# Will this change to a Trainium2 kernel pass its check?

The kernel runs 3 model parts in a row (dcn, ernie, nllbd) on the 8 cores of one Trainium2 chip. It is written with Tile and Bass and kept as a source tree under src/, which a build step joins into one file. The check builds it, runs it in the instruction-level simulator with the race detector on, and compares the outputs with a reference. The source before the change passes.

## The change

~~~diff
--- a/src/nllbd/memory.py
+++ b/src/nllbd/memory.py
@@ -4,12 +4,13 @@
 BF16 = mybir.dt.bfloat16
 def run(k, turned, banks):
     nc, n, t = k.nc, k.stream.get("nllbd.mem"), k.new("nllbd.mem.t")
-    for i in range(c.KT):
-        pt = k.arena.bank(turned[i % 2], (128, c.MEM_TILES, 128), BF16, name="turn")
-        for j in range(c.MEM_TILES):
-            nc.tensor.transpose(pt[:, j, :], n[:, j, i :: c.KT], k.ident[:])
-        (nc.scalar.copy if i % 2 else nc.vector.tensor_copy)(t[:, i, :], pt[:].rearrange("p t n -> p (t n)"))
-        if i == c.KT - 1:
+    for i in range(0, c.KT, 2):
+        pt = k.arena.bank(turned[i // 2 % 2], (128, 2, c.MEM_TILES, 128), BF16, name="turn")
+        for b in range(2):
+            for j in range(c.MEM_TILES):
+                nc.tensor.transpose(pt[:, b, j, :], n[:, j, i + b :: c.KT], k.ident[:])
+        nc.scalar.copy(t[:, i : i + 2, :], pt[:].rearrange("p b t n -> p b (t n)"))
+        if i == c.KT - 2:
             k.stream.release("nllbd.mem")
         yield
     proj.heads(k, proj.small(k, "ck"), t, "b_ck", k.new("nllbd.ck")[:], banks[0])
--- a/src/nllbd/plan.py
+++ b/src/nllbd/plan.py
@@ -11,13 +11,13 @@
 SMALL = {"memory": ("ck", "cv"), "small": ("q", "k", "v", "o", "cq", "co")}
 MEM, RUN = "dcn.d3", "nllbd.run"
 BUFFERS = [
-    ("nllbd.vec.raw", (6, 1664), BF16, "dcn.load", MEM),
+    ("nllbd.vec.raw", (6, 1664), BF16, "dcn.load", "ernie.qkv"),
     ("nllbd.vec.cols", (128, ROWS), F32, "dcn.load", RUN),
     ("nllbd.rows", (1, len(BIAS_ROWS), 128), BF16, "dcn.load", RUN),
-    ("nllbd.tq", (c.POS, 1), F32, "dcn.load", MEM),
-    ("nllbd.tk", (c.POS, c.POS), F32, "dcn.load", MEM),
+    ("nllbd.tq", (c.POS, 1), F32, "dcn.load", "ernie.qkv"),
+    ("nllbd.tk", (c.POS, c.POS), F32, "dcn.load", "ernie.qkv"),
     ("nllbd.mask", (c.POS, c.POS), BF16, "dcn.load", RUN),
-    ("nllbd.mem.t", (128, c.KT, c.MEM), BF16, MEM, "ernie.qkv"),
+    ("nllbd.mem.t", (128, c.KT, c.MEM), BF16, MEM, "early.attn"),
     ("nllbd.ck", (128, c.MEM), BF16, MEM, RUN),
     ("nllbd.cv", (128, c.MEM_TILES, c.OWN), BF16, MEM, RUN),
     ("nllbd.take", WIDE, BF16, "dcn.load", RUN),
--- a/src/schedule.py
+++ b/src/schedule.py
@@ -69,6 +69,8 @@
         qkv.own(k)
         dcn_out.send(k, [0, 1, 2])
         qkv.peer(k)
+        k.nllbd_vec.cast(5)
+        nllbd_tables.mask(k)
         steps(k.memory, 1)
         work = other_work(k, late)
         fill = lambda gap: [work[step]() for step in FILL.get(gap, ())]
@@ -97,11 +99,10 @@
             next(work, None)
 def first_layer(k, me, other):
     nc = k.nc
-    warm.spin(k, 7, 36)
+    warm.spin(k, 7, 24)
     load.turn(k, 0)
     load.turn(k, 1)
-    k.dcn_vec.cast(6)
-    both(cross.Layer(k, 0, [0, 1]))
+    both(cross.Layer(k, 0, [0, 1]), lambda: k.dcn_vec.cast(6))
     d1 = deep.First(k, [2, 3, 4, 5])
     d1.part(0)
     d1.part(1)
@@ -130,20 +131,18 @@
         second.relu(bank, h2, "d2")
     norm.variance(k, 3)
     deep.share(k, "d3", h2, [6, 7])
+    norm.finish(k)
     third = deep.Own(k, "d3", h2, [0, 1, 2, 3], 1, "d3", "n")
     for m in range(dcn_config.KT):
         third.product(m)
-    k.nllbd_vec.cast(5)
-    nllbd_tables.mask(k)
-    k.memory = memory.run(k, [4, 5], [2, 3])
-    steps(k.memory, 8)
-    norm.finish(k)
     for m in range(dcn_config.KT):
         third.close(m)
-    warm.spin(k, 7, 30)
     norm.output(k, third.acc)
-def both(layer):
+    k.memory = memory.run(k, [6, 7], [2, 3])
+    steps(k.memory, 4)
+def both(layer, between=lambda: None):
     layer.part(0)
+    between()
     layer.part(1)
     layer.finish()
 def other_work(k, part):
~~~

## Review

The diff moves the memory turn, the vector cast and the mask in src/schedule.py and changes lifetimes in src/nllbd/plan.py. Starting from the schedule hunks: in which order do the phases, banks and steps stand around the moved calls?

~~~text
$ cat -n src/schedule.py | sed -n '1,80p'
1	from contextlib import ExitStack
2	from concourse import mybir
3	from src.common import consts, norms, warm
4	from src.common.arena import Arena
5	from src.common.exchange import Exchange
6	from src.common.kernel import Kernel
7	from src.common.pipeline import Pipes
8	from src.common.spmd import Core
9	from src.common.stream import CALM, SLOT, SLOW, Stream
10	from src.dcn import config as dcn_config
11	from src.dcn import cross, deep, load, norm
12	from src.dcn import out as dcn_out
13	from src.dcn import plan as dcn_plan
14	from src.ernie import attention, mlp, oproj, qkv
15	from src.ernie import config as ernie_config
16	from src.ernie import out as ernie_out
17	from src.ernie import plan as ernie_plan
18	from src.ernie import tables as ernie_tables
19	from src.nllbd import config as nllbd_config
20	from src.nllbd import inputs, layer, memory
21	from src.nllbd import plan as nllbd_plan
22	from src.nllbd import tables as nllbd_tables
23	BF16 = mybir.dt.bfloat16
24	ET = mybir.EngineType
25	STAGES = [
26	    *("dcn.load", "dcn.c0", "dcn.d1", "dcn.c1", "dcn.d2", "dcn.d3", "ernie.qkv"),
27	    *("early.attn", "early.mlp", "nllbd.mem", "nllbd.run", "late.attn", "late.mlp"),
28	]
29	BESIDE = {
30	    "late.attn": {"early.attn", "early.mlp", "nllbd.mem", "nllbd.run"},
31	    "late.mlp": {"early.mlp", "nllbd.mem", "nllbd.run"},
32	}
33	RING = 27
34	def buffers():
35	    ring = [("ring", (128, RING * SLOT // 2), BF16, STAGES[0], STAGES[-1])]
36	    fixed = [(n, s, d, STAGES[0], STAGES[-1]) for n, s, d in consts.BUFFERS]
37	    return ring + fixed + dcn_plan.BUFFERS + ernie_plan.BUFFERS + nllbd_plan.BUFFERS
38	def shards():
39	    return dcn_config.shards() | ernie_config.shards() | nllbd_config.shards()
40	def run(tc, ins, outs):
41	    nc = tc.nc
42	    k = Kernel(tc, ins, outs)
43	    with ExitStack() as stack:
44	        k.arena = Arena(tc, STAGES, buffers(), BESIDE)
45	        k.arena.open(stack)
46	        k.y0 = nc.dram_tensor("y0_rank0", [1024, 1024], BF16)
47	        k.y1 = nc.dram_tensor("y1_rank0", [768, 1024], BF16)
48	        landing = dcn_plan.SHARED + ernie_plan.SHARED + nllbd_plan.SHARED
49	        for name in landing:
50	            k.new(name)
51	        shared = [k[n][:] for n in landing] + [k.y0[:, :], k.y1[:, :]]
52	        me, other = Core(nc.sync), Core(nc.scalar)
53	        x = load.tiles(k)
54	        load.fetch(k, x, 0, me, nc.sync)
55	        load.fetch(k, x, 1, other, nc.scalar)
56	        load.vectors(k, nc.scalar)
57	        k.pipes = Pipes(tc)
58	        k.stream = Stream(tc, k.arena.sbuf_pool, k.arena.where["ring"], RING, nc.sync)
59	        dcn = dcn_plan.loads(ins, me)
60	        k.stream.follow(dcn)
61	        consts.build(k)
62	        k.exchange = stack.enter_context(Exchange(tc, sems=26, shared=shared))
63	        norms.load_tables(k)
64	        stages(k, me, other)
65	def stages(k, me, other):
66	    with k.tc.manual_schedule(engines={ET.PE, ET.Activation, ET.DVE, ET.Pool, ET.SP}):
67	        first_layer(k, me, other)
68	        early, late = ernie_config.EARLY, ernie_config.LATE
69	        qkv.own(k)
70	        dcn_out.send(k, [0, 1, 2])
71	        qkv.peer(k)
72	        steps(k.memory, 1)
73	        work = other_work(k, late)
74	        fill = lambda gap: [work[step]() for step in FILL.get(gap, ())]
75	        front(k, early, fill)
76	        layer.run(k, [4, 5, 6, 7], fill, lambda: stored_early(k), lambda: stored_late(k, fill))
77	        k.exchange.finish()
78	FILL = {
79	    "mo": ["attend"] * 2,
80	    "x1": ["attend"] * 2,
~~~

Lines 25-32 show the stage order dcn.load to late.mlp, and lines 69-72 show qkv.own, dcn_out.send, qkv.peer, then one step of memory. Lines 97 on, where the other hunks lie, are not shown yet. From the hunk on first_layer: what stands between the vector casts, the memory steps and the norm calls?

~~~text
$ cat -n src/schedule.py | sed -n '81,160p'
81	    "up": ["attend"],
82	    "pp": ["attend"] * 2,
83	    "over": ["attend"] * 2 + ["own"],
84	    "softmax 0": ["peer"],
85	    "m0": ["send x1"],
86	    "y0": ["norm"],
87	    "norm c": ["up 0", "up 1"],
88	    "m1": ["join 0 1", "up 2", "up 3"],
89	    "y1": ["join 2 3", "up 4"],
90	    "norm m": ["up 5"],
91	    "hid": ["join 4 5", "down 0", "down 1"],
92	    "end": ["send pp", "add"],
93	}
94	def steps(work, n=None):
95	    for _ in work if n is None else range(n):
96	        if n is not None:
97	            next(work, None)
98	def first_layer(k, me, other):
99	    nc = k.nc
100	    warm.spin(k, 7, 36)
101	    load.turn(k, 0)
102	    load.turn(k, 1)
103	    k.dcn_vec.cast(6)
104	    both(cross.Layer(k, 0, [0, 1]))
105	    d1 = deep.First(k, [2, 3, 4, 5])
106	    d1.part(0)
107	    d1.part(1)
108	    d1.finish()
109	    ernie_tables.fetch(k, other, nc.scalar)
110	    both(cross.Layer(k, 1, [0, 1]))
111	    deep.share(k, "d2", k["dcn.h1o"], [6, 7])
112	    nllbd_tables.vectors(k, nc.scalar)
113	    nllbd_tables.fetch(k, nc.scalar)
114	    ernie, nllbd = ernie_plan.loads(k.ins, me), nllbd_plan.loads(k.ins, me)
115	    k.stream.depth = CALM
116	    k.stream.follow(nllbd[:2] + ernie[:3])
117	    k.stream.depth = SLOW
118	    k.stream.follow(ernie[3:] + nllbd[2:])
119	    c2 = cross.Layer(k, 2, [0, 1])
120	    c2.part(0)
121	    ernie_tables.build(k, 6)
122	    c2.part(1)
123	    c2.finish()
124	    second, h2 = deep.Own(k, "d2", k["dcn.h1o"], [4, 5], 2), k.new("dcn.h2o")
125	    second.product(0)
126	    norm.center(k, 2)
127	    second.product(1)
128	    for bank in range(2):
129	        second.close(bank)
130	        second.relu(bank, h2, "d2")
131	    norm.variance(k, 3)
132	    deep.share(k, "d3", h2, [6, 7])
133	    third = deep.Own(k, "d3", h2, [0, 1, 2, 3], 1, "d3", "n")
134	    for m in range(dcn_config.KT):
135	        third.product(m)
136	    k.nllbd_vec.cast(5)
137	    nllbd_tables.mask(k)
138	    k.memory = memory.run(k, [4, 5], [2, 3])
139	    steps(k.memory, 8)
140	    norm.finish(k)
141	    for m in range(dcn_config.KT):
142	        third.close(m)
143	    warm.spin(k, 7, 30)
144	    norm.output(k, third.acc)
145	def both(layer):
146	    layer.part(0)
147	    layer.part(1)
148	    layer.finish()
149	def other_work(k, part):
150	    out = oproj.Output(k, part, [0, 1])
151	    up, down = mlp.Up(k, part, [(2, 3), (0, 1)]), mlp.Down(k, part, [[0, 1, 2, 3]] * 2)
152	    def norm():
153	        norms.load_tables(k)
154	        oproj.peer(k, part, 2)
155	    def half(i):
156	        down.product(i)
157	        down.keep(i)
158	    def send():
159	        down.exchange()
160	        k.stream.release(*("ernie." + n for n in ("o", "gate", "up", "down")))
~~~

Lines 134-144 show the memory steps and cast(5) before norm.finish and the closes; in the change the four turns follow norm.output on banks 6 and 7 and cast(5) follows qkv.peer. Hazards so far: SBUF lifetimes, bank reuse, the ring slot of nllbd.mem, the columns that cast(6) writes. From the plan.py hunk: which buffers and stages stand there?

~~~text
$ cat -n src/nllbd/plan.py | sed -n '1,75p'
1	from concourse import mybir
2	from src.common.stream import Load, packed
3	from src.nllbd import config as c
4	F32, BF16 = mybir.dt.float32, mybir.dt.bfloat16
5	ALL = (128, c.KT, c.POS)
6	WIDE = (c.POS, 1024)
7	NORMS = ("g_a", "b_a", "g_c", "b_c", "g_m", "b_m")
8	OWN = ("b_q", "b_k", "b_cq", "b_ck", "b_up")
9	BIAS_ROWS = ("b_v", "b_cv", "b_o", "b_co", "b_down")
10	ROWS = 8 * len(NORMS) + 4 + 8
11	SMALL = {"memory": ("ck", "cv"), "small": ("q", "k", "v", "o", "cq", "co")}
12	MEM, RUN = "dcn.d3", "nllbd.run"
13	BUFFERS = [
14	    ("nllbd.vec.raw", (6, 1664), BF16, "dcn.load", MEM),
15	    ("nllbd.vec.cols", (128, ROWS), F32, "dcn.load", RUN),
16	    ("nllbd.rows", (1, len(BIAS_ROWS), 128), BF16, "dcn.load", RUN),
17	    ("nllbd.tq", (c.POS, 1), F32, "dcn.load", MEM),
18	    ("nllbd.tk", (c.POS, c.POS), F32, "dcn.load", MEM),
19	    ("nllbd.mask", (c.POS, c.POS), BF16, "dcn.load", RUN),
20	    ("nllbd.mem.t", (128, c.KT, c.MEM), BF16, MEM, "ernie.qkv"),
21	    ("nllbd.ck", (128, c.MEM), BF16, MEM, RUN),
22	    ("nllbd.cv", (128, c.MEM_TILES, c.OWN), BF16, MEM, RUN),
23	    ("nllbd.take", WIDE, BF16, "dcn.load", RUN),
24	    ("nllbd.x1", WIDE, F32, RUN, RUN),
25	    ("nllbd.x2", WIDE, F32, RUN, RUN),
26	    ("nllbd.xn", WIDE, BF16, RUN, RUN),
27	    ("nllbd.bn", (c.POS, 2, 6), F32, RUN, RUN),
28	    ("nllbd.mv", (c.POS, 3), F32, RUN, RUN),
29	    ("nllbd.h", ALL, BF16, RUN, RUN),
30	    ("nllbd.qk", (128, 2, c.POS), BF16, RUN, RUN),
31	    ("nllbd.v", (c.POS, 1, c.OWN), BF16, RUN, RUN),
32	    ("nllbd.p", (c.POS, 2, c.MEM), BF16, RUN, RUN),
33	    ("nllbd.pt", (128, 2, c.MEM_TILES, c.POS), BF16, RUN, RUN),
34	    ("nllbd.tops", (c.POS, 4), F32, RUN, RUN),
35	    ("nllbd.work", (128, c.POS), F32, RUN, RUN),
36	    ("nllbd.mix", (128, 2, c.POS), BF16, RUN, RUN),
37	    ("nllbd.y", (c.POS, 3, c.OWN), BF16, RUN, RUN),
38	    ("nllbd.hid", (128, 4, c.POS), BF16, RUN, RUN),
39	    ("nllbd.part", (c.POS, 8, c.OWN), BF16, RUN, RUN),
40	    ("nllbd.out", WIDE, BF16, RUN, RUN),
41	]
42	LANDING = [
43	    *((f"nllbd.m{i}", ALL, BF16, "dcn.load", RUN) for i in range(2)),
44	    *((f"nllbd.y{i}", (c.POS, 8, c.OWN), BF16, "dcn.load", RUN) for i in range(3)),
45	    ("nllbd.parts", (c.POS, 8, c.OWN), BF16, "dcn.load", RUN),
46	]
47	BUFFERS += LANDING
48	SHARED = ["nllbd.take", *(name for name, *_ in LANDING)]
49	def loads(ins, core):
50	    w = {n: ins["nllbd_w_" + n] for names in (*SMALL.values(), ("up", "down")) for n in names}
51	    rows = {n: packed(a, c.KT) for n, a in w.items()}
52	    for n in ("o", "co"):
53	        rows[n] = w[n].rearrange("(k p) n -> p k n", p=128)
54	    rows["down"] = packed(w["down"], 4)
55	    def several(load):
56	        parts = [(lambda t, i=i: t[:, i], rows[n]) for i, n in enumerate(SMALL[load])]
57	        return Load("nllbd." + load, (len(parts), 8, 128), parts)
58	    up = Load("nllbd.up", (8, c.HIDDEN), [(lambda t: t[:], rows["up"])])
59	    down = Load("nllbd.down", (4, 1024), [(lambda t: t[:], rows["down"])])
60	    mem = ins["nllbd_mem"].rearrange("(t p) f -> p t f", p=128)
61	    return [Load("nllbd.mem", (c.MEM_TILES, 1024), [(lambda t: t[:], mem)]), several("memory"), several("small"), up, down]
~~~

Line 20 of src/nllbd/plan.py ends nllbd.mem.t with ernie.qkv and the change lets it live to early.attn; lines 14, 17 and 18 end the raw tiles at dcn.d3 and go to ernie.qkv. How are the lifetimes of src/common/arena.py, named by the import in line 4 of schedule.py, turned into offsets?

~~~text
$ grep -rnE '.*' src/common/arena.py
1:from concourse import bass, mybir
2:LIMIT = 207 * 1024
3:BANKS = 8
4:BANK_BYTES = 2048
5:def _size(shape, dtype):
6:    n = mybir.dt.size(dtype)
7:    for d in shape[1:]:
8:        n *= d
9:    return -(-n // 64) * 64
10:class Arena:
11:    def __init__(self, tc, stages, buffers, beside):
12:        self.tc, self.where, self.specs, self.when = tc, {}, {}, {}
13:        place = {name: i for i, name in enumerate(stages)}
14:        for name, shape, dtype, first, last in buffers:
15:            assert name not in self.specs, name
16:            self.specs[name] = (shape, dtype)
17:            used = set(stages[place[first] : place[last] + 1])
18:            self.when[name] = used, used.union(*(beside.get(s, ()) for s in used))
19:        self._place()
20:    def _meet(self, a, b):
21:        (a, near_a), (b, near_b) = self.when[a], self.when[b]
22:        return bool(a & near_b or b & near_a)
23:    def _place(self):
24:        size = {n: _size(*spec) for n, spec in self.specs.items()}
25:        for name in sorted(size, key=lambda n: (-size[n], n)):
26:            at = 0
27:            for lo, hi in sorted((self.where[o], self.where[o] + size[o]) for o in self.where if self._meet(o, name)):
28:                if at + size[name] <= lo:
29:                    break
30:                at = max(at, hi)
31:            self.where[name] = at
32:        self.top = max(self.where[n] + size[n] for n in size)
33:        assert self.top <= LIMIT, f"SBUF plan needs {self.top} bytes per partition: {sorted((-s, n) for n, s in size.items())[:50]}"
34:    def open(self, stack):
35:        self.sbuf_pool = stack.enter_context(self.tc.tile_pool(name="arena", bufs=1))
36:        self.psum_pool = stack.enter_context(self.tc.tile_pool(name="banks", bufs=1, space=bass.MemoryType.PSUM))
37:    def sb(self, name):
38:        shape, dtype = self.specs[name]
39:        return self.sbuf_pool.tile(list(shape), dtype, name=name.replace(".", "_"), offset=self.where[name])
40:    def bank(self, index, shape, dtype=mybir.dt.float32, name="acc"):
(42 lines in all)
~~~

Lines 17 to 31 of arena.py place tiles first-fit from the largest down, and two tiles can share bytes only when their stages do not meet; line 39 hands the offset to the pool. What ernie tiles have lifetimes that meet those of nllbd.mem.t or of the raw tiles, in the plan imported in line 17 of schedule.py?

~~~text
$ cat -n src/ernie/plan.py | sed -n '1,70p'
1	from concourse import mybir
2	from src.common.stream import Load, halves, packed
3	from src.common.spmd import span
4	from src.ernie import config as c
5	F32, BF16 = mybir.dt.float32, mybir.dt.bfloat16
6	BOTH = (128, 2 * c.KT, c.TOK)
7	QKV, ATTN = "ernie.qkv", "late.attn"
8	BUFFERS = [
9	    ("ernie.vec.raw", (4, 512), BF16, "dcn.load", "dcn.d3"),
10	    ("ernie.vec.cols", (128, 16), F32, "dcn.load", "late.mlp"),
11	    ("ernie.vec.short", (128, 16), BF16, "dcn.load", "late.mlp"),
12	    ("ernie.tab.n", (c.TILE, 4, c.DIM // 2), BF16, "dcn.load", "dcn.d3"),
13	    ("ernie.tab.d", (c.TILE, 4, c.DIM), BF16, "dcn.load", "dcn.d3"),
14	    ("ernie.tab", (128, 2, c.TOK), BF16, "dcn.load", QKV),
15	    ("ernie.tabr", (128, 2, c.TOK), F32, QKV, QKV),
16	    ("ernie.turn", (128, 128), BF16, "dcn.load", QKV),
17	    ("ernie.tq", (128, 2), F32, "dcn.load", "dcn.d3"),
18	    ("ernie.tk", (128, 4, c.KEYS), F32, "dcn.load", "dcn.d3"),
19	    ("ernie.mask", (128, 2, 4, c.KEYS), BF16, "dcn.load", ATTN),
20	    ("ernie.sq", BOTH, BF16, QKV, QKV),
21	    ("ernie.r", (128, c.TOK), F32, QKV, QKV),
22	    ("ernie.rs", (128, c.TOK), F32, QKV, QKV),
23	    ("ernie.gx", BOTH, BF16, QKV, QKV),
24	    ("ernie.k", (128, 1, c.TOK), BF16, QKV, "late.mlp"),
25	    ("ernie.vr", (128, c.TOK), BF16, QKV, QKV),
26	    ("ernie.vo", (c.KEYS, c.KEY_TILES, c.DIM), BF16, QKV, "late.mlp"),
27	    ("ernie.qs", (128, 2, 2, c.TOK), BF16, QKV, QKV),
28	    ("ernie.rope", (128, 2, 2, 2, c.TOK), BF16, QKV, QKV),
29	    ("ernie.keys", (128, 4, c.TOK), BF16, "dcn.load", ATTN),
30	    ("ernie.v", (128, c.KEY_TILES, c.DIM), BF16, "dcn.load", ATTN),
31	    ("ernie.q", (128, c.UNITS, c.HEADS, c.ROWS), BF16, QKV, ATTN),
32	    ("ernie.tops", (128, c.UNITS, 2), F32, QKV, ATTN),
33	]
34	SHARED = ["ernie.keys", "ernie.v"]
35	def part_buffers(part):
36	    n, tiles, name = part.n, part.units[0] // 2 + 1, part.name
37	    block = (128, c.KT, n)
38	    attn, rest = name + ".attn", name + ".mlp"
39	    own = [
40	        ("p", (128, 3, tiles, 128), BF16, attn, attn),
41	        ("pt", (128, 2, tiles, 128), BF16, attn, attn),
42	        ("work", (128, 128), F32, attn, attn),
43	        ("mo", (128, c.HEADS, n), BF16, attn, rest),
44	        ("x1", block, F32, rest, rest),
45	        ("x1o", block, BF16, rest, rest),
46	        ("gx", (128, 2 * c.KT, 2, n), BF16, rest, rest),
47	        ("sq", (128, 2 * c.KT, 2, n), BF16, rest, rest),
48	        ("r", (128, 2 * n), F32, rest, rest),
49	        ("act", (128, 2, 2, part.group, 2 * n), BF16, rest, rest),
50	        ("hid", (128, c.MT, 2 * n), BF16, rest, rest),
51	        ("part", (128, 2, 2, c.KT, n), BF16, rest, rest),
52	        ("yo", block, BF16, rest, rest),
53	        *((f"out{i}", (rows, c.HALF), BF16, rest, rest) for i, rows in enumerate(part.tiles)),
54	    ]
55	    landing = [("mp", (128, c.HEADS, n), BF16), ("x1p", (128, 3, c.KT, n), BF16), ("pp", (128, 4, c.KT, n), BF16)]
56	    own += [(s, shape, d, "dcn.load", rest) for s, shape, d in landing]
57	    return [(f"{name}.{s}", *spec) for s, *spec in own]
58	BUFFERS += part_buffers(c.EARLY) + part_buffers(c.LATE)
59	SHARED += [f"{p.name}.{s}" for p in (c.EARLY, c.LATE) for s in ("mp", "x1p", "pp")]
60	def loads(ins, core):
61	    w = {n: ins[f"ernie_w_{n}"] for n in ("q", "k", "v", "o", "gate", "up", "down")}
62	    own_first = list(enumerate(core.halves(c.HALF)))
63	    def rows(n, start):
64	        return packed(w[n][span(start, c.HALF), :], c.KT)
65	    kv = [(lambda t, h=h, i=i: t[:, h, i], rows(n, start)) for h, start in own_first for i, n in enumerate(("k", "v"))]
66	    out = [Load("ernie.kv", (2, 2, c.KT, c.DIM), kv), *halves("ernie.q", core, w["q"], c.HALF)]
67	    heads = [
68	        (lambda t, h=h: t[:, h * c.HEADS : (h + 1) * c.HEADS], w["o"][span(start, 1024), :].rearrange("(k p) n -> p k n", p=128))
69	        for h, start in enumerate(core.halves(1024))
70	    ]
~~~

Line 20 of src/ernie/plan.py gives ernie.sq the stage ernie.qkv, line 10 lets ernie.vec.cols live on. Still open are the columns that the moved cast(6) and cast(5) write, the mask, and which other lines use them, from the diff's names. Who reads the columns, the mask and the raw tiles?

~~~text
$ grep -rnE 'vec|\.mask|col\(|\.tq|\.tk|\.bank\(|mem\.t|k\.memory|nllbd\.mem|^def (cast|mask|vectors)' src/nllbd
src/nllbd/proj.py:14:    k.nc.scalar.activation(out, acc(0), ACT.Identity, bias=k.nllbd_vec.col(bias), scale=scale)
src/nllbd/proj.py:21:    ps = k.arena.bank(bank, (n, tiles, c.OWN), F32, name="rows")
src/nllbd/proj.py:37:    for engine, cols in ((k.nc.vector, slice(0, 640)), (k.nc.gpsimd, slice(640, 1024))):
src/nllbd/inputs.py:17:    nc, v = k.nc, k.nllbd_vec
src/nllbd/inputs.py:21:        nc.vector.bn_stats(bn[:, i, :], x[:, cols])
src/nllbd/inputs.py:22:    nc.vector.bn_aggr(mv[:, 0:2], bn[:])
src/nllbd/inputs.py:26:        nc.vector.tensor_scalar(xn[:, cols], x[:, cols], mean, r, op0=ALU.subtract, op1=ALU.mult)
src/nllbd/inputs.py:29:        pt = k.arena.bank(bank, (128, 4, c.POS), mybir.dt.bfloat16, name="turn")
src/nllbd/inputs.py:34:            gain, bias = v.col("g_" + which, b), v.col("b_" + which, b)
src/nllbd/inputs.py:38:                nc.vector.tensor_scalar(h[:, b, :], pt[:, i, :], gain, bias, op0=ALU.mult, op1=ALU.add)
src/nllbd/tables.py:4:from src.common.vectors import Vectors
src/nllbd/tables.py:8:def vectors(k, engine):
src/nllbd/tables.py:10:    k.nllbd_vec = Vectors(k, "nllbd.vec", items, engine)
src/nllbd/tables.py:12:    rows, tq = k.new("nllbd.rows"), k.new("nllbd.tq")
src/nllbd/tables.py:18:def mask(k):
src/nllbd/tables.py:20:        col = k.nllbd_vec.col(bias)
src/nllbd/tables.py:21:        k.nc.vector.tensor_scalar(col, col, c.SCALE, None, op0=ALU.mult)
src/nllbd/tables.py:22:    tk, m = k.new("nllbd.tk"), k.new("nllbd.mask")
src/nllbd/tables.py:24:    k.nc.vector.tensor_scalar(m[:], tk[:], k["nllbd.tq"][:], c.NEG, op0=ALU.is_gt, op1=ALU.mult)
src/nllbd/mlp.py:11:        bias = k.nllbd_vec.col("b_up", m)
src/nllbd/mlp.py:12:        if acc.bank(m):
src/nllbd/mlp.py:13:            k.nc.vector.tensor_scalar(hid[:, m, :], acc(m), bias, 0.0, op0=ALU.add, op1=ALU.max)
src/nllbd/mlp.py:20:        ps = k.arena.bank(bank, (c.POS, 512), name="part")
src/nllbd/mlp.py:23:        (nc.vector.tensor_copy if h else nc.scalar.copy)(part[:, 4 * h : 4 * h + 4, :].rearrange("p s n -> p (s n)"), ps[:])
src/nllbd/plan.py:14:    ("nllbd.vec.raw", (6, 1664), BF16, "dcn.load", MEM),
src/nllbd/plan.py:15:    ("nllbd.vec.cols", (128, ROWS), F32, "dcn.load", RUN),
src/nllbd/plan.py:17:    ("nllbd.tq", (c.POS, 1), F32, "dcn.load", MEM),
src/nllbd/plan.py:18:    ("nllbd.tk", (c.POS, c.POS), F32, "dcn.load", MEM),
src/nllbd/plan.py:19:    ("nllbd.mask", (c.POS, c.POS), BF16, "dcn.load", RUN),
src/nllbd/plan.py:20:    ("nllbd.mem.t", (128, c.KT, c.MEM), BF16, MEM, "ernie.qkv"),
src/nllbd/plan.py:61:    return [Load("nllbd.mem", (c.MEM_TILES, 1024), [(lambda t: t[:], mem)]), several("memory"), several("small"), up, down]
src/nllbd/memory.py:6:    nc, n, t = k.nc, k.stream.get("nllbd.mem"), k.new("nllbd.mem.t")
src/nllbd/memory.py:8:        pt = k.arena.bank(turned[i % 2], (128, c.MEM_TILES, 128), BF16, name="turn")
src/nllbd/memory.py:11:        (nc.scalar.copy if i % 2 else nc.vector.tensor_copy)(t[:, i, :], pt[:].rearrange("p t n -> p (t n)"))
src/nllbd/memory.py:13:            k.stream.release("nllbd.mem")
src/nllbd/attention.py:14:        s = k.arena.bank(banks[h], (c.POS, n), F32, name="score")
src/nllbd/attention.py:20:    mixed, sums = (k.arena.bank(b, (128, c.POS), F32, name="mix") for b in banks[:2])
src/nllbd/attention.py:22:        turned = k.arena.bank(banks[2 + h], (rows, tiles, c.POS), BF16, name="turn")
src/nllbd/attention.py:25:        (nc.scalar.copy if h else nc.vector.tensor_copy)(pt[:rows, h, :tiles], turned[:])
src/nllbd/attention.py:43:    attend(k, qk[:, 0, :], qk[:, 1, :], part, k["nllbd.mask"][:], 0, banks, fill)
~~~

For cast(6), which the change puts between part(0) and part(1) of cross.Layer: how does src/dcn/cross.py, imported in line 11 of schedule.py, read the cast columns, its banks and its exchange in each part?

~~~text
$ grep -rnE '.*' src/dcn/cross.py
1:from concourse import mybir
2:from src.common.matmul import Accumulators, project, strided
3:from src.dcn import config as c
4:ALU = mybir.AluOpType
5:class Layer:
6:    def __init__(self, k, i, banks):
7:        self.k, self.i = k, i
8:        self.acc = Accumulators(k, banks, c.ROWS, c.KT)
9:    def part(self, peer):
10:        k, i = self.k, self.i
11:        w = strided(k.stream.get(f"dcn.c{i}.{peer}")[:], c.KT)
12:        x = k[f"dcn.x{i}{'op'[peer]}"]
13:        project(k, self.acc, range(c.KT), [(w, 0, x, c.KT)], first=not peer, last=bool(peer))
14:        k.stream.release(f"dcn.c{i}.{peer}")
15:    def finish(self):
16:        k, i, acc, nc = self.k, self.i, self.acc, self.k.nc
17:        first, xo = k["dcn.x0o"], k[f"dcn.x{i}o"]
18:        out, tmp = k.new(f"dcn.x{i + 1}o"), k.new("dcn.tmp")
19:        for m in range(c.KT):
20:            bias = k.dcn_vec.col(f"c{i}", m)
21:            nc.vector.scalar_tensor_tensor(tmp[:, m, :], acc(m), bias, first[:, m, :], op0=ALU.add, op1=ALU.mult)
22:        nc.vector.tensor_tensor(out[:], tmp[:], xo[:], op=ALU.add)
23:        if i < 2:
24:            k.exchange.swap([(k[f"dcn.x{i + 1}p"][:], out[:])])
~~~

cross.py reads the cast columns in line 20, in finish, and lines 9-14 of part do not, so cast(6) between the parts is no early read. tables.py line 22 creates nllbd.tk inside mask. norm.finish now precedes third.product: which banks, tiles and exchanges do finish and output of src/dcn/norm.py use?

~~~text
$ grep -rnE '.*' src/dcn/norm.py
1:from concourse import mybir
2:from src.common import norms
3:from src.dcn import config as c
4:ALU = mybir.AluOpType
5:ACT = mybir.ActivationFunctionType
6:HALVES = (slice(0, c.KT // 2), slice(c.KT // 2, c.KT))
7:def center(k, bank):
8:    nc, x = k.nc, k["dcn.x3o"]
9:    own, send, cen, sq = (k.new("dcn." + n) for n in ("stat.o", "stat.s", "cen", "sq"))
10:    ps = norms.column_sums(k, bank, [x[:]], c.ROWS)
11:    nc.scalar.activation(own[:, 0, :], ps[:], ACT.Identity, scale=-1.0 / c.HALF)
12:    for blocks in HALVES:
13:        nc.vector.tensor_tensor(cen[:, blocks], x[:, blocks], norms.over(own[:, 0, :], c.KT // 2), op=ALU.add)
14:        nc.scalar.activation(sq[:, blocks], cen[:, blocks], ACT.Square)
15:    nc.scalar.activation(send[:, 0, :], ps[:], ACT.Identity, scale=1.0 / c.HALF)
16:def variance(k, bank):
17:    ps = norms.column_sums(k, bank, [k["dcn.sq"][:]], c.ROWS)
18:    own, send = k["dcn.stat.o"], k["dcn.stat.s"]
19:    k.nc.scalar.activation(send[:, 1, :], ps[:], ACT.Identity, scale=1.0 / c.HALF)
20:    k.exchange.swap([(k["dcn.stat.p"][:], send[:])])
21:    k.nc.scalar.activation(own[:, 1, :], ps[:], ACT.Identity, scale=1.0 / c.HALF)
22:def finish(k):
23:    nc, cen = k.nc, k["dcn.cen"]
24:    both, r, t = k.new("dcn.small"), k.new("dcn.r"), k.new("dcn.t")
25:    nc.vector.tensor_tensor(both[:, 0:2, :], k["dcn.stat.o"][:], k["dcn.stat.p"][:], op=ALU.add)
26:    d, var, sq = (both[:, i, :] for i in range(3))
27:    nc.vector.scalar_tensor_tensor(sq, d, 0.5, d, op0=ALU.mult, op1=ALU.mult)
28:    nc.vector.tensor_tensor(var, var, sq, op=ALU.add)
29:    norms.rstd(k, sq, var, c.EPS, scale=0.5, out=r[:])
30:    nc.vector.scalar_tensor_tensor(t[:], norms.over(d, c.KT), -0.5, cen[:], op0=ALU.mult, op1=ALU.add)
31:    for blocks in HALVES:
32:        nc.vector.tensor_tensor(t[:, blocks], t[:, blocks], norms.over(r[:], c.KT // 2), op=ALU.mult)
33:def output(k, acc):
34:    out, t = k.new("dcn.yo"), k["dcn.t"]
35:    for m in range(c.KT):
36:        k.nc.vector.scalar_tensor_tensor(
37:            out[:, m, :], t[:, m, :], k.dcn_vec.col("g", m), acc(m), op0=ALU.mult, op1=ALU.add
38:        )
39:    k.exchange.swap([(k["dcn.yp"][:, m, :], out[:, m, c.LEAD :]) for m in range(c.KT)])
~~~

The bank shape in the diff and the first-fit of arena.py need sizes: what are c.MEM, c.MEM_TILES and c.TOK?

~~~text
$ grep -rnE '^ *(MEM|MEM_TILES|KT|POS|TOK|SLOT|OWN|DIM|KEYS|KEY_TILES|HEADS|UNITS|ROWS|CALM|SLOW|TILE|HALF|MT|HIDDEN)\b.*=|SLOT,|self.order|def (cast|bank|new|col|get|release|follow)|\.bank\(|assert|LIMIT' src
src/ernie/config.py:3:TOK = 192
src/ernie/config.py:4:TILE = 96
src/ernie/config.py:5:HALF = 512
src/ernie/config.py:6:KT = HALF // 128
src/ernie/config.py:7:HEADS = 8
src/ernie/config.py:8:DIM = 128
src/ernie/config.py:9:ROWS = 16
src/ernie/config.py:10:UNITS = TOK // ROWS
src/ernie/config.py:11:KEYS = 32
src/ernie/config.py:12:KEY_TILES = TOK // KEYS
src/ernie/config.py:13:HIDDEN = 768
src/ernie/config.py:14:MT = HIDDEN // 128
src/ernie/tables.py:30:    pt = k.arena.bank(bank, (128, 4, c.TILE), BF16, name="turn")
src/ernie/attention.py:22:            ps = k.arena.bank(at, (128, 4, 4, c.KEYS), F32, name="score")
src/ernie/attention.py:35:        pt = k.arena.bank(turned[turn % len(turned)], (128, c.KEY_TILES, 128), BF16, name="turn")
src/ernie/attention.py:41:        out = k.arena.bank(mixed[turn % len(mixed)], (128, 2, 128), F32, name="mix")
src/ernie/qkv.py:51:    pt = k.arena.bank(STAT, (c.KEYS, c.KEY_TILES, c.DIM), BF16, name="turn")
src/ernie/qkv.py:60:    rot = k.arena.bank(bank, (128, n, c.TOK), F32, name="rot")
src/ernie/out.py:9:            pt = k.arena.bank(banks[2 * t + i], (rows, n, 128), BF16, name="turn")
src/nllbd/proj.py:21:    ps = k.arena.bank(bank, (n, tiles, c.OWN), F32, name="rows")
src/nllbd/config.py:1:POS = 96
src/nllbd/config.py:3:KT = 8
src/nllbd/config.py:4:DIM = 64
src/nllbd/config.py:5:HEADS = 2
src/nllbd/config.py:6:OWN = HEADS * DIM
src/nllbd/config.py:7:MEM = 384
src/nllbd/config.py:8:MEM_TILES = MEM // 128
src/nllbd/config.py:9:HIDDEN = 512
src/nllbd/inputs.py:29:        pt = k.arena.bank(bank, (128, 4, c.POS), mybir.dt.bfloat16, name="turn")
src/nllbd/mlp.py:12:        if acc.bank(m):
src/nllbd/mlp.py:20:        ps = k.arena.bank(bank, (c.POS, 512), name="part")
src/nllbd/plan.py:8:OWN = ("b_q", "b_k", "b_cq", "b_ck", "b_up")
src/nllbd/plan.py:10:ROWS = 8 * len(NORMS) + 4 + 8
src/nllbd/plan.py:12:MEM, RUN = "dcn.d3", "nllbd.run"
src/nllbd/memory.py:8:        pt = k.arena.bank(turned[i % 2], (128, c.MEM_TILES, 128), BF16, name="turn")
src/nllbd/attention.py:14:        s = k.arena.bank(banks[h], (c.POS, n), F32, name="score")
src/nllbd/attention.py:20:    mixed, sums = (k.arena.bank(b, (128, c.POS), F32, name="mix") for b in banks[:2])
src/nllbd/attention.py:22:        turned = k.arena.bank(banks[2 + h], (rows, tiles, c.POS), BF16, name="turn")
src/schedule.py:9:from src.common.stream import CALM, SLOT, SLOW, Stream
src/dcn/config.py:2:ROWS = 256
(69 lines in all)
~~~

norm.py lines 22-32 show vector work and norms.rstd without a bank in finish; output swaps dcn.yo in line 39. MEM_TILES is 384/128 = 3, so a pair takes 2*3*128*2 = 1536 of 2048 bytes. The release of nllbd.mem now comes after third.close: how does src/common/stream.py order loads?

~~~text
$ grep -rnE '[a-z]' src/common/stream.py
1:import math
2:from concourse import mybir
3:from src.common.spmd import span
6:def pieces(dst, src):
7:    rows, width = dst.shape[1], 2 * math.prod(dst.shape[2:])
8:    n = max(1, PIECE // width)
9:    for at in range(0, rows, n):
10:        to = min(at + n, rows)
11:        yield dst[:, at:to], src[:, at:to]
12:def fetch(tc, engine, sem, moves, tiles):
13:    with tc.tile_critical(done={(sem, 16 * len(moves)): tiles}):
14:        for dst, src in moves:
15:            engine.dma_start(out=dst, in_=src).then_inc(sem, 16)
16:class Load:
17:    def __init__(self, name, shape, parts):
18:        self.name, self.shape, self.parts = name, shape, parts
19:        self.slots = -(-2 * math.prod(shape) // SLOT)
20:class Stream:
21:    def __init__(self, tc, pool, base, slots, engine):
22:        self.tc, self.pool, self.base, self.n, self.engine = tc, pool, base, slots, engine
23:        self.sems = [tc.alloc_semaphore(f"move{i}") for i in range(SEMS)]
24:        self.loads, self.cursor, self.moves, self.depth = [], 0, 0, FAST
25:        self.owner = [None] * slots
26:        self.tiles = {}
27:    def take(self, load):
28:        at = self.cursor if self.cursor + load.slots <= self.n else 0
29:        if any(self.owner[at : at + load.slots]):
30:            return None
31:        self.owner[at : at + load.slots] = [load.name] * load.slots
32:        self.cursor = (at + load.slots) % self.n
33:        name, dtype = "w_" + load.name.replace(".", "_"), mybir.dt.bfloat16
34:        self.tiles[load.name] = self.pool.tile([128, *load.shape], dtype, name=name, offset=self.base + at * SLOT)
35:        return self.tiles[load.name]
36:    def issue(self, load, tile):
37:        moves = [piece for view, src in load.parts for piece in pieces(view(tile), src)]
38:        assert len(moves) + self.depth <= SEMS, load.name
39:        done = {(self.sems[(self.moves + i) % SEMS], 16): [tile] for i in range(len(moves))}
40:        with self.tc.tile_critical(done=done):
41:            for i, (dst, src) in enumerate(moves):
42:                turn, at = divmod(self.moves + i - self.depth, SEMS)
(70 lines in all)
~~~

cast(5) and mask now follow qkv.peer, and the rest of the memory generator is not shown. From the names Vectors, col, k.new and memory in the diff and the earlier output: where does the generator end, and which lines create and read the raw tiles?

~~~text
$ grep -rnE 'steps\(|yield|proj\.(heads|rows|small)|mem\.t|\.cast\(|def cast|def col|\.raw|self\.cols|self\.bank|def new|def bank|BANK_BYTES|def mask|nllbd\.(tk|tq|rows|mask)|iota|rstd\(|STAT\b|self\.tiles|nllbd_tables' src
src/ernie/tables.py:26:    k.ernie_vec.cast(bank)
src/ernie/tables.py:36:    nc.gpsimd.iota(tk[:], pattern=[[1, 4], [c.STRIDE, c.KEYS]], base=0, channel_multiplier=0, allow_small_or_imprecise_dtypes=True)
src/ernie/mlp.py:34:        self.k, self.part, self.banks, self.accs = k, part, banks, {}
src/ernie/mlp.py:37:        k, use = self.k, self.banks[half]
src/ernie/plan.py:9:    ("ernie.vec.raw", (4, 512), BF16, "dcn.load", "dcn.d3"),
src/ernie/attention.py:8:        self.banks = scores, turned, mixed
src/ernie/attention.py:17:        banks, out = self.banks[0], []
src/ernie/attention.py:34:        k, turned, tiles = self.k, self.banks[1], self.units[turn] // 2 + 1
src/ernie/attention.py:40:        k, mixed, tiles = self.k, self.banks[2], self.units[turn] // 2 + 1
src/ernie/attention.py:70:        yield
src/ernie/qkv.py:7:KV, STAT, Q, ROT = 4, 5, (6, 7, 0, 1), (2, 3)
src/ernie/qkv.py:29:    ps = norms.column_sums(k, STAT, [k["ernie.sq"][:]], c.TOK)
src/ernie/qkv.py:31:    norms.rstd(k, r[:], ps[:], c.EPS, scale=1.0 / (2 * c.HALF), more=[(rs[:], k.root[:])])
src/ernie/qkv.py:51:    pt = k.arena.bank(STAT, (c.KEYS, c.KEY_TILES, c.DIM), BF16, name="turn")
src/ernie/oproj.py:8:        self.k, self.part, self.banks = k, part, banks
src/ernie/oproj.py:12:            self.acc = Accumulators(k, self.banks, 512 // (c.KT // len(self.banks)), c.KT, used=part.n)
src/ernie/oproj.py:20:            for bank in range(len(self.banks)):
src/ernie/oproj.py:36:    norms.rstd(k, r[:], ps[:], c.EPS, scale=1.0 / (2 * c.HALF))
src/nllbd/proj.py:22:    row = k["nllbd.rows"][:, plan.BIAS_ROWS.index(bias), :]
src/nllbd/proj.py:30:        yield
src/nllbd/layer.py:11:    proj.output(k, 0, proj.small(k, "o"), k["nllbd.m0"], "b_o", x0, x1, banks[0], fill)
src/nllbd/layer.py:16:    proj.output(k, 1, proj.small(k, "co"), k["nllbd.m1"], "b_co", x1, x2, banks[0], fill)
src/nllbd/inputs.py:24:    norms.rstd(k, r, mv[:, 1:2], c.EPS)
src/nllbd/tables.py:12:    rows, tq = k.new("nllbd.rows"), k.new("nllbd.tq")
src/nllbd/tables.py:17:    fetch_group(k.tc, engine, k.tc.alloc_semaphore("nllbd_tables"), moves, [rows, tq])
src/nllbd/tables.py:18:def mask(k):
src/nllbd/tables.py:22:    tk, m = k.new("nllbd.tk"), k.new("nllbd.mask")
src/nllbd/tables.py:23:    k.nc.gpsimd.iota(tk[:], pattern=[[1, 2], [2, c.PART]], base=0, channel_multiplier=0, allow_small_or_imprecise_dtypes=True)
src/nllbd/tables.py:24:    k.nc.vector.tensor_scalar(m[:], tk[:], k["nllbd.tq"][:], c.NEG, op0=ALU.is_gt, op1=ALU.mult)
src/nllbd/plan.py:14:    ("nllbd.vec.raw", (6, 1664), BF16, "dcn.load", MEM),
src/nllbd/plan.py:16:    ("nllbd.rows", (1, len(BIAS_ROWS), 128), BF16, "dcn.load", RUN),
src/nllbd/plan.py:17:    ("nllbd.tq", (c.POS, 1), F32, "dcn.load", MEM),
src/nllbd/plan.py:18:    ("nllbd.tk", (c.POS, c.POS), F32, "dcn.load", MEM),
src/nllbd/plan.py:19:    ("nllbd.mask", (c.POS, c.POS), BF16, "dcn.load", RUN),
src/nllbd/plan.py:20:    ("nllbd.mem.t", (128, c.KT, c.MEM), BF16, MEM, "ernie.qkv"),
src/nllbd/memory.py:6:    nc, n, t = k.nc, k.stream.get("nllbd.mem"), k.new("nllbd.mem.t")
src/nllbd/memory.py:14:        yield
src/nllbd/memory.py:15:    proj.heads(k, proj.small(k, "ck"), t, "b_ck", k.new("nllbd.ck")[:], banks[0])
src/nllbd/memory.py:16:    yield
src/nllbd/memory.py:17:    yield from proj.row_tiles(k, proj.small(k, "cv"), t, c.MEM_TILES, "b_cv", k.new("nllbd.cv")[:], banks[1])
(88 lines in all)
~~~

stream.py lines 28-35 take slots only when unowned; release was not shown. memory.py lines 15-17 read nllbd.mem.t for ck and then in row_tiles. tables.py 22-24 create and read the tables; cast was not shown. Whether the last reads lie within early.attn, and in what order the ring frees slots, is open: where are k.memory, owner and raw used?

~~~text
$ grep -rnE 'k\.memory|self\.owner|self\.loads|def (front|stored|release|follow|get|cast)|raw\b|attention\.[A-Z]\w+\(|oproj\.Output|mlp\.(Up|Down)\(|inputs\.\w+\(|self\.engine\.|def (heads|row_tiles)|\.proj\(|for .* in attention|self\.cursor' src
src/ernie/plan.py:9:    ("ernie.vec.raw", (4, 512), BF16, "dcn.load", "dcn.d3"),
src/ernie/qkv.py:44:        raw, ahead = ahead, _query(k, g + 1) if g < 3 else None
src/ernie/qkv.py:46:        rope(k, out, raw, copies[:, g % 2], tmp[:, g % 2], ROT[g % 2])
src/ernie/qkv.py:49:    raw, v = k.new("ernie.vr"), k.new("ernie.vo")
src/ernie/qkv.py:50:    k.nc.vector.tensor_tensor(raw[:], k.kv_acc(1), r[:], op=ALU.mult)
src/ernie/qkv.py:53:        k.nc.tensor.transpose(pt[:, t, :], raw[:, t * c.KEYS : (t + 1) * c.KEYS], k.ident[:])
src/ernie/qkv.py:56:def rope(k, out, raw, copy, tmp, bank):
src/ernie/qkv.py:57:    nc, tab, n = k.nc, k["ernie.tabr"], raw.shape[1]
src/ernie/qkv.py:59:    nc.scalar.copy(copy, raw)
src/ernie/qkv.py:64:    nc.vector.tensor_tensor(a, raw, cos, op=ALU.mult)
src/nllbd/proj.py:11:def heads(k, w, x, bias, out, bank, scale=1.0):
src/nllbd/proj.py:18:def row_tiles(k, w, x, tiles, bias, out, bank):
src/nllbd/layer.py:8:    inputs.norm(k, x0, "a", banks[2:4], fill)
src/nllbd/layer.py:12:    inputs.norm(k, x1, "c", banks[2:4], fill)
src/nllbd/layer.py:18:    inputs.norm(k, x2, "m", banks[2:4], fill)
src/nllbd/plan.py:14:    ("nllbd.vec.raw", (6, 1664), BF16, "dcn.load", MEM),
src/schedule.py:72:        steps(k.memory, 1)
src/schedule.py:138:    k.memory = memory.run(k, [4, 5], [2, 3])
src/schedule.py:139:    steps(k.memory, 8)
src/schedule.py:150:    out = oproj.Output(k, part, [0, 1])
src/schedule.py:151:    up, down = mlp.Up(k, part, [(2, 3), (0, 1)]), mlp.Down(k, part, [[0, 1, 2, 3]] * 2)
src/schedule.py:173:def stored_early(k):
src/schedule.py:176:def stored_late(k, fill):
src/schedule.py:179:def front(k, part, fill):
src/schedule.py:180:    here = attention.Attention(k, part, [(4,), (5,)], [6], [7])
src/schedule.py:181:    late = attention.Attention(k, ernie_config.LATE, [(0, 1), (5, 6)], [2], [3])
src/schedule.py:185:        steps(k.memory, 1)
src/schedule.py:188:    out = oproj.Output(k, part, [4])
src/schedule.py:194:    up = mlp.Up(k, part, [(6, 7), (4, 5)])
src/schedule.py:200:    down = mlp.Down(k, part, [[6], [7]])
src/schedule.py:208:    inputs.hand_over(k, k[part.name + ".out0"])
src/dcn/config.py:15:def row_tiles(pair):
src/dcn/plan.py:10:    ("dcn.vec.raw", (7, 1536), BF16, "dcn.load", "dcn.d3"),
src/common/stream.py:24:        self.loads, self.cursor, self.moves, self.depth = [], 0, 0, FAST
src/common/stream.py:25:        self.owner = [None] * slots
src/common/stream.py:28:        at = self.cursor if self.cursor + load.slots <= self.n else 0
src/common/stream.py:29:        if any(self.owner[at : at + load.slots]):
src/common/stream.py:31:        self.owner[at : at + load.slots] = [load.name] * load.slots
src/common/stream.py:32:        self.cursor = (at + load.slots) % self.n
src/common/stream.py:44:                    self.engine.wait_ge(self.sems[at], 16 if i >= self.depth else 16 * (turn + 1))
(53 lines in all)
~~~

The listing shows k.memory stepped at schedule.py lines 72, 139 and 185; line 185 is in front, after the Attention objects of lines 180-181, so an early.attn end for nllbd.mem.t likely covers row_tiles. Its lines did not show cast or release in full, so raw tile reads and ring frees stay open. Does the changed kernel pass the check?

## Verdict

1. The change turns the memory in four pairs after norm.output, casts the nllbd vectors and builds the mask after qkv.peer, moves norm.finish ahead of third.product, cast(6) between two parts, and lengthens four lifetimes.
2. SBUF sharing: arena.py 17-31 lets tiles share bytes only when their stages do not meet. nllbd.tk is created in tables.py 22 and nllbd.tq read in line 24, now after qkv.peer. Ending at dcn.d3 they could share with ernie.sq (ernie/plan.py 20); the diff ends them, and nllbd.vec.raw, at ernie.qkv, which closes this. nllbd.mem.t is read by memory.py 15 and 17, stepped at schedule.py 72 and 185; early.attn likely covers both.
3. Bank size: MEM_TILES is 3, so 2*3*128*2 = 1536 bytes fit the 2048 of arena.py 4.
4. Step count: the generator yields four times before heads, and steps(4) stops there, as steps(8) did after eight.
5. Columns: cross.py reads c0 in line 20, in finish, after cast(6). b_ck is read by proj.py 14 after cast(5), and mask scales before layer.run.
6. norm.finish (norm.py 22-32) names no bank and reads the swap issued in variance.
7. Open: the release code of stream.py, the body of cast, and the total against the limit in arena.py 33. nllbd.mem is still released before qkv.own, so a cycle is unlikely. The lifetimes weigh most, and they come out covered.

Forecast: passes.

## The check

~~~text
tile_stack_dcn_ernie_nllbd.py: 39 modules, 1630 lines
Relative error of output 0 in the simulator: 4.450e-03
Relative error of output 1 in the simulator: 5.392e-03
Relative error of output 2 in the simulator: 6.300e-03
1 passed
~~~

## What the pass rests on

The check passed, with relative errors of 4.450e-03, 5.392e-03 and 6.300e-03. The body of cast was not shown. From the Vectors import in src/nllbd/tables.py line 4: when does cast read the raw tile, and on which engine?

~~~text
$ grep -rnE '.*' src/common/vectors.py
1:from concourse import mybir
2:from src.common.stream import fetch
3:class Vectors:
4:    def __init__(self, k, name, items, engine):
5:        self.k, self.at, self.groups, moves = k, {}, [], []
6:        self.raw, self.tile = k.new(name + ".raw"), k.new(name + ".cols")
7:        self.short = k.new(name + ".short") if name + ".short" in k.arena.specs else None
8:        for key, views, m in items:
9:            if not self.groups or self.groups[-1][0] != m:
10:                self.groups.append([m, 0])
11:            g = len(self.groups) - 1
12:            self.at[key] = g, self.groups[g][1]
13:            for v in views:
14:                row = self.groups[g][1]
15:                moves.append((self.rows(g)[row : row + 1], v.rearrange("(o n) -> o n", o=1)))
16:                self.groups[g][1] += 1
17:        self.first = [0]
18:        for m, rows in self.groups:
19:            self.first.append(self.first[-1] + m * even(rows))
20:        fetch(k.tc, engine, k.tc.alloc_semaphore(name.replace(".", "_")), moves, [self.raw])
21:    def rows(self, g):
22:        at = 128 * sum(m for m, _ in self.groups[:g])
23:        return self.raw[:, at : at + 128 * self.groups[g][0]]
24:    def cast(self, bank):
25:        nc, n = self.k.nc, self.first[-1]
26:        pt = self.k.arena.bank(bank, (128, n), mybir.dt.bfloat16, name="turn")
27:        for g, (m, rows) in enumerate(self.groups):
28:            for b in range(m):
29:                at = self.first[g] + b * even(rows)
30:                nc.tensor.transpose(pt[:, at : at + rows], self.rows(g)[:rows, b::m], self.k.ident[:rows, :rows])
31:        for g, (m, rows) in enumerate(self.groups):
32:            blocks = slice(self.first[g], self.first[g + 1])
33:            tiles = [t[:, blocks].rearrange("p (m r) -> p m r", m=m)[:, :, :rows] for t in (pt, self.tile, self.short) if t]
34:            for out in tiles[1:]:
35:                nc.vector.tensor_copy(out, tiles[0])
36:    def place(self, key, index):
37:        g, row = self.at[key]
38:        view, b = divmod(index, self.groups[g][0])
39:        return self.first[g] + b * even(self.groups[g][1]) + row + view
40:    def col(self, key, index=0):
(56 lines in all)
~~~

arena.py line 39 hands an explicit offset to the pool. Should nllbd.vec.raw end at dcn.d3 again, a later tile could be created over it before the cast: how does lib/concourse/tile.py treat a tile created over the bytes of a tile still in use?

~~~text
$ grep -rnE 'offset|overlap|released|waiting for tile|use.?after|conflict' lib/concourse/tile.py
(library or docs, not printed)
~~~

cast(5) comes after qkv.peer in the change: in src/ernie/qkv.py, where are the tiles of the stage ernie.qkv, among them ernie.sq, created, and on which side of the moved calls?

~~~text
$ grep -rnE 'k\.new|^def |nc\.|new\(' src/ernie/qkv.py
8:def own(k):
9:    k.new("ernie.gx"), k.new("ernie.sq")
13:def _scaled(k, half, x):
16:def _kv(k, half):
19:def _query(k, g):
24:def peer(k):
28:    r, tab = k.new("ernie.r"), k.new("ernie.tabr")
30:    rs = k.new("ernie.rs")
34:    nc.vector.tensor_tensor(tab[:], k["ernie.tab"][:], norms.over(rs[:], 2), op=ALU.mult)
35:    own, copies, tmp = k.new("ernie.k"), k.new("ernie.qs"), k.new("ernie.rope")
42:    q = k.new("ernie.q")
48:def values(k, r):
49:    raw, v = k.new("ernie.vr"), k.new("ernie.vo")
50:    k.nc.vector.tensor_tensor(raw[:], k.kv_acc(1), r[:], op=ALU.mult)
53:        k.nc.tensor.transpose(pt[:, t, :], raw[:, t * c.KEYS : (t + 1) * c.KEYS], k.ident[:])
54:    k.nc.scalar.copy(v[:], pt[:])
56:def rope(k, out, raw, copy, tmp, bank):
59:    nc.scalar.copy(copy, raw)
62:        nc.tensor.matmul(rot[:, i, :], lhsT=k["ernie.turn"][:], rhs=copy[:, i, :], start=i == 0, stop=i == n - 1)
64:    nc.vector.tensor_tensor(a, raw, cos, op=ALU.mult)
65:    nc.vector.tensor_tensor(b, rot[:], sin, op=ALU.mult)
68:    nc.vector.tensor_tensor(out, a, b, op=ALU.add)
~~~

vectors.py line 30 reads the raw tile by tensor-engine transposes in cast; qkv.py line 9 creates ernie.gx and ernie.sq in own, before the moved cast. What do the pages in docs say of a tile created over bytes of a tile not yet released?

~~~text
$ grep -rnE 'tile slot|offset=|releas.*(slot|tile|read)|same bytes|overlap.*tile|deadlock' docs
(library or docs, not printed)
~~~

The page 02-tile.md, line 48, says that tiles placed with offset= may overlap, and that Tile adds the waits: the first write to such a tile is held back for the last use of every tile that was written on those bytes before it. With the three raw lifetimes ending at dcn.d3 again, does the build still find an order?

The end stage ernie.qkv of nllbd.vec.raw, nllbd.tq and nllbd.tk in src/nllbd/plan.py keeps arena.py from placing tiles of the stage ernie.qkv, such as ernie.sq, on their bytes. With the end at dcn.d3, such a tile would likely lie there. Its first write in qkv.own or qkv.peer would wait for the release of the raw tile or nllbd.tq, whose last readers, cast(5) and mask, follow qkv.peer in the manual order. Those engines stand at the earlier write or its readers, so Tile's scheduler should find a cycle.

~~~diff
--- a/src/nllbd/plan.py
+++ b/src/nllbd/plan.py
@@ -11,11 +11,11 @@
 SMALL = {"memory": ("ck", "cv"), "small": ("q", "k", "v", "o", "cq", "co")}
 MEM, RUN = "dcn.d3", "nllbd.run"
 BUFFERS = [
-    ("nllbd.vec.raw", (6, 1664), BF16, "dcn.load", "ernie.qkv"),
+    ("nllbd.vec.raw", (6, 1664), BF16, "dcn.load", MEM),
     ("nllbd.vec.cols", (128, ROWS), F32, "dcn.load", RUN),
     ("nllbd.rows", (1, len(BIAS_ROWS), 128), BF16, "dcn.load", RUN),
-    ("nllbd.tq", (c.POS, 1), F32, "dcn.load", "ernie.qkv"),
-    ("nllbd.tk", (c.POS, c.POS), F32, "dcn.load", "ernie.qkv"),
+    ("nllbd.tq", (c.POS, 1), F32, "dcn.load", MEM),
+    ("nllbd.tk", (c.POS, c.POS), F32, "dcn.load", MEM),
     ("nllbd.mask", (c.POS, c.POS), BF16, "dcn.load", RUN),
     ("nllbd.mem.t", (128, c.KT, c.MEM), BF16, MEM, "early.attn"),
     ("nllbd.ck", (128, c.MEM), BF16, MEM, RUN),
~~~

The build likely stops with a deadlock in Tile's scheduler: a tile of the stage ernie.qkv waits for the slot of nllbd.vec.raw or nllbd.tq, which only the later cast or mask frees.

~~~text
tile_stack_dcn_ernie_nllbd.py: 39 modules, 1630 lines
E   concourse.bass_interp.DeadlockException: Deadlock detected!
E   Tile ernie_gx_1823 (needed by I-1825, InstTensorTensor from src/common/norms.py:21) is waiting for a slot of tag 'offset=116736 bytes=3072 bufs=1 align_bytes=32' of pool 'arena' (bufs=1); live tiles on the bytes of that tag's free slots: nllbd_vec_raw_964.
E   Tile w_nllbd_down_2536 (needed by I-4889, InstRemoteWaitInc from src/common/stream.py:40) is waiting for a slot of tag 'offset=73728 bytes=8192 bufs=1 align_bytes=32' of pool 'arena' (bufs=1); live tiles on the bytes of that tag's free slots: w_ernie_kv_1013, w_nllbd_memory_1004.
E   If tiles on the same bytes must be live at the same time, give one of them other bytes, for example with offset= or a larger ring window.
Core 0 deadlocked waiting for tile slot ernie_gx_1823 (space=SB, bytes=393216, tag=Some("offset=116736 bytes=3072 bufs=1 align_bytes=32_arena_95")) in I-1825
Core 0 deadlocked waiting for tile slot w_nllbd_down_2536 (space=SB, bytes=1048576, tag=Some("offset=73728 bytes=8192 bufs=1 align_bytes=32_arena_95")) in I-4889
(cores stuck: [0]; every core's waits and its program are in check.log)
1 failed
~~~

## Why

The change moves cast(5), which reads nllbd.vec.raw, behind qkv.own and qkv.peer. src/nllbd/plan.py extends that tile's life to ernie.qkv, so src/common/arena.py keeps it off the bytes of tiles of that stage, and the check passed. With the ends of nllbd.vec.raw, nllbd.tq and nllbd.tk set back to dcn.d3, Tile's scheduler stopped at the build: ernie.gx, created in qkv.own, waited for a slot on whose bytes nllbd.vec.raw was still live. The message names neither nllbd.tq nor nllbd.tk, and the run does not isolate their part; the longer life of nllbd.mem.t was not set back. In these runs the kernel held where the planned life of nllbd.vec.raw reached the stage in which cast(5) stood, and failed where it ended at dcn.d3 while cast(5) followed qkv.peer.

Read before the verdict: src/schedule.py:1-80, src/schedule.py:81-160, src/nllbd/plan.py:1-75, src/ernie/plan.py:1-70.
